# Will this change to a Trainium2 kernel pass its check?

The kernel runs 3 model parts in a row (gemma1b, dsv2, olmo1) on the 8 cores of one Trainium2 chip. It is written with Tile and Bass and kept as a source tree under src/, which a build step joins into one file. The check builds it, runs it in the instruction-level simulator with the race detector on, and compares the outputs with a reference. The source before the change passes.

## The change

~~~diff
--- a/src/phases/last.py
+++ b/src/phases/last.py
@@ -16,33 +16,33 @@
     attend_d.mix(k, 1, 1, 5)
     finish.turn_all_rows(k, 1, (2, 3))
     out.end_scales(k, 0, 6)
-    for j in range(6):
-        up(0, j)
+    up(0, 0), up(0, 1), up(0, 2)
     finish.start(k, 2, 6)
+    up(0, 3)
     finish.end(k, 2, 7)
     attend_d.send(k, 1, [k.m["y0b", 2]])
+    up(0, 4), up(0, 5)
     act_tables.use(k, "silu")
     mlp.silu(k, 0)
     mlp.product(k, 0)
-    up(1, 0)
+    project.prepare(k)
+    finish.turn_rows(k, 2, (4, 5))
     down(0, 0, 1, 2, 3, banks=(5, 6, 7, 5))
     out.w_o(k, 1, 4)
     out.residual(k, 1, 4)
-    project.prepare(k)
     out.send(k, 1, 4)
     k.m["kT free"] = [k.m["up done", 2], k.m["rows", "y0_0"], k.m["rows", "y0_1"]]
     inputs.load_keys(k, 0, [k.m["query", 1, 1], k.m["kn", 1, 1], k.m["d_v", 1]])
     for i in range(3):
         inputs.load_projection(k, i, k.m["down 1", 2])
     inputs.load_keys(k, 1, [k.m["kn", 1, 1], k.m["d_v", 1], k.m["d_out", 1]])
-    up(1, 1)
+    up(1, 0), up(1, 1)
     turn_keys(k, (4, 5), 0, 1)
     up(1, 2), up(1, 3)
     turn_keys(k, (4, 5), 2, 3)
     inputs.load_keys(k, 2, k.m["keys read", 0])
     up(1, 4), up(1, 5)
     mlp.silu(k, 1)
-    finish.turn_rows(k, 2, (4, 5))
     mlp.finish(k, 0, 6)
     project.send(k)
     inputs.load_wo(k, [k.m["y1b", 0, 1], k.m["d_mix", 1].read])
--- a/src/phases/mlp.py
+++ b/src/phases/mlp.py
@@ -5,10 +5,10 @@
 UP = ((0, 2), (1, 3))
 def stream_for_dsv2(k):
     inputs.load_up(k, "w_up", 1, 0, 9, k.m["hT", 0])
+    d_inputs.load_kv(k)
+    d_inputs.load_tiles(k, "w_lift", 0, 4)
     inputs.load_down(k, 0, 3)
     inputs.load_down(k, 3, 7)
-    d_inputs.load_kv(k)
-    d_inputs.load_tiles(k, "w_lift", 0, 4)
     d_inputs.load_tiles(k, "w_q", 0, 16, [k.m["head scale", "q", 1], k.m["xo"]])
 def gemma1b_down(k, g, banks=(0, 1, 2)):
     for c in range(3):
@@ -23,9 +23,10 @@
         12: [lambda: out.late_residual(k, 2, 4, 5)],
         13: [lambda: out.late_residual(k, 3, 4, 5)],
     }.get(n, []) + {
-        11: [lambda: fold.fold_tile(k, "wkv", 0), lambda: fold.fold_tile(k, "wkv", 1)],
-        12: [lambda: fold.fold_tile(k, "wkv", 2)],
-        13: [lambda: fold.fold_tile(k, "wkv", 3)],
+        9: [lambda: fold.fold_tile(k, "wkv", 0)],
+        10: [lambda: fold.fold_tile(k, "wkv", 1)],
+        11: [lambda: fold.fold_tile(k, "wkv", 2)],
+        12: [lambda: fold.fold_tile(k, "wkv", 3)],
     }.get(n, [])
 def late(k, j):
     mlp.late_tile(k, 2, j, UP[j % 2])
~~~

## Review

The diff moves up, finish.turn_rows, project.prepare and the wkv folds, and swaps queue order in mlp.stream_for_dsv2. This look, from the first hunk, reads src/phases/last.py from line 1 to line 75: which modules do these names come from, and what stands around the moved calls?

~~~text
$ cat -n src/phases/last.py | sed -n '1,75p'
1	from src.common import act_tables
2	from src.dsv2 import attend as attend_d
3	from src.dsv2 import mlp, out, rows
4	from src.gemma1b import finish
5	from src.olmo1 import attend, inputs, project
6	from src.olmo1 import out as o_out
7	from src.phases.keys import turn_keys
8	from src.phases.mlp import UP
9	def dsv2_mlp_and_olmo1(k):
10	    up = lambda g, j: mlp.up_tile(k, g, j, UP[j % 2])
11	    def down(g, *quads, banks=(0, 1, 2, 3)):
12	        for n in quads:
13	            mlp.down(k, g, n // 2, n % 2, banks[n], n % 2 == 1)
14	    out.start_scales(k, 0)
15	    attend_d.mix(k, 1, 0, 4)
16	    attend_d.mix(k, 1, 1, 5)
17	    finish.turn_all_rows(k, 1, (2, 3))
18	    out.end_scales(k, 0, 6)
19	    for j in range(6):
20	        up(0, j)
21	    finish.start(k, 2, 6)
22	    finish.end(k, 2, 7)
23	    attend_d.send(k, 1, [k.m["y0b", 2]])
24	    act_tables.use(k, "silu")
25	    mlp.silu(k, 0)
26	    mlp.product(k, 0)
27	    up(1, 0)
28	    down(0, 0, 1, 2, 3, banks=(5, 6, 7, 5))
29	    out.w_o(k, 1, 4)
30	    out.residual(k, 1, 4)
31	    project.prepare(k)
32	    out.send(k, 1, 4)
33	    k.m["kT free"] = [k.m["up done", 2], k.m["rows", "y0_0"], k.m["rows", "y0_1"]]
34	    inputs.load_keys(k, 0, [k.m["query", 1, 1], k.m["kn", 1, 1], k.m["d_v", 1]])
35	    for i in range(3):
36	        inputs.load_projection(k, i, k.m["down 1", 2])
37	    inputs.load_keys(k, 1, [k.m["kn", 1, 1], k.m["d_v", 1], k.m["d_out", 1]])
38	    up(1, 1)
39	    turn_keys(k, (4, 5), 0, 1)
40	    up(1, 2), up(1, 3)
41	    turn_keys(k, (4, 5), 2, 3)
42	    inputs.load_keys(k, 2, k.m["keys read", 0])
43	    up(1, 4), up(1, 5)
44	    mlp.silu(k, 1)
45	    finish.turn_rows(k, 2, (4, 5))
46	    mlp.finish(k, 0, 6)
47	    project.send(k)
48	    inputs.load_wo(k, [k.m["y1b", 0, 1], k.m["d_mix", 1].read])
49	    inputs.load_values(k, 2, k.m["y0 read"])
50	    inputs.load_values(k, 3, ())
51	    mlp.product(k, 1)
52	    out.start_scales(k, 1)
53	    down(1, 0, 1, 2, 3)
54	    finish.send_rows(k)
55	    out.end_scales(k, 1, 5)
56	    act_tables.use(k, "exp")
57	    up(2, 0)
58	    up(2, 1)
59	    turn_keys(k, (6, 7), 4, 5)
60	    project.center(k, 4)
61	    for i in range(3):
62	        project.project(k, i, 5)
63	    project.token_scales(k, 4)
64	    turn_keys(k, (6, 7), 6, 7)
65	    inputs.load_values(k, 1, k.m["keys read", 1])
66	    up(2, 2)
67	    project.rotate(k, 4, 5)
68	    mlp.finish(k, 1, 4)
69	    turn_keys(k, (6, 7), 8, 9, 10, 11)
70	    inputs.load_values(k, 0, k.m["keys read", 2])
71	    rows.rows(k, 0, 5)
72	    for name in ("y0_0", "y0_1", "y0_2", "y1_0"):
73	        k.finished.output(k.sp, name)
74	    attend.scores(k, 0, 96, 4)
75	    up(2, 3)
~~~

The names come from src/gemma1b/finish.py, src/olmo1/project.py and src/dsv2/mlp.py, and finish.turn_rows now stands before the waits lists of line 33. This look follows finish.turn_rows, finish.start and finish.end: which banks, tiles and semaphores do they use?

~~~text
$ cat -n src/gemma1b/finish.py | sed -n '1,75p'
1	from src.common.consts import Batch
2	from src.common.kit import ALU, F32, I32
3	from src.common.norms import squares, token_scale
4	from src.common.ops import act_copy, copy, tt, turn
5	from src.gemma1b.config import EACH, KT
6	from src.gemma1b.mlp import total
7	from src.gemma1b.out import norm_end, norm_room, norm_start, own
8	def start(k, g, bank):
9	    y, ready = total(k, g, bank)
10	    k.banks.free[bank] = norm_start(k, g, y, ready, k.g["g_m2"])
11	def y0_of(k, g):
12	    return k.sb[f"yr_src{g}"][:, 0:9, :]
13	def end(k, g, bank):
14	    sb, y = k.sb, y0_of(k, g)
15	    a = norm_end(k, g, bank)
16	    k.dve.wait(a)
17	    sq, yg = norm_room(k, g)
18	    k.m["y0b", g] = tt(k.dve, y, yg, sb["x1"][:, :, own(g)], ALU.add)
19	    if g < 2:
20	        k.m["y0 sq", g] = squares(k, y, k.m["y0b", g], sq)
21	def send(k, g, bank):
22	    sb, src = k.sb, k.sb[f"yr_src{g}"]
23	    ones = [sb["twos"][:] if kt < 7 else sb["ones"][:] for kt in range(KT)]
24	    ready = [k.m["y0 sq", g], k.m["twos"]]
25	    scale = src.bitcast(F32)[:].rearrange("p a b -> p (a b)")[:, 72:88]
26	    a = token_scale(k, norm_room(k, g)[0], ready, scale, 2048, bank, ones)
27	    k.m["yr", g] = k.exchange.gather(sb[f"yr{g}"].bitcast(I32)[:].rearrange("p r a b -> p r (a b)"), src.bitcast(I32)[:].rearrange("p a b -> p (a b)"),
28	                                      "R p f -> S p R f", after=[a, k.m["y0b", g]])
29	def _turn(k, n, src, out, banks):
30	    done = []
31	    for b, k0, k1 in ((banks[0], 0, 5), (banks[1], 5, 9)):
32	        k.pe.wait(k.banks.free[b])
33	        for kt in range(k0, k1):
34	            t = turn(k, k.banks.turn(b, n, 128, 128 * (kt - k0)), src[:, kt, :], k.c["ident"], mark=kt == k1 - 1)
35	        k.act.wait(t)
36	        e = k.banks.free[b] = act_copy(k, out[:, 128 * k0 : 128 * k1], k.banks.turn(b, n, 128 * (k1 - k0)))
37	        done.append(e)
38	    return done
39	def spread_rows(k, g):
40	    k.pool.wait(k.m["yr", g], k.m["up done", 2], k.pool.last)
41	    out = k.sb[f"y0_side{g}"][:].rearrange("p k (r t) -> p r k t", r=8)
42	    k.m["y0 side", g] = copy(k.pool, out, k.sb[f"yr{g}"][:, :, 0:9, :])
43	def turn_all_rows(k, g, banks):
44	    k.pe.wait(k.m["y0 side", g])
45	    k.act.wait(k.m["up done", 2])
46	    done = _turn(k, 128, k.sb[f"y0_side{g}"], k.sb[f"y0_rows{g}"], banks)
47	    k.m["rows", f"y0_{g}"] = k.stream.load(k.rows[f"y0_{g}"][:, :], k.sb[f"y0_rows{g}"][:], done)
48	def turn_rows(k, g, banks):
49	    sb = k.sb
50	    k.pe.wait(k.m["y0b", g])
51	    done = _turn(k, EACH, y0_of(k, g), sb["y0_tok"], banks)
52	    k.act.wait(done)
53	    batch = Batch(k, k.act, f"y0_own{g}")
54	    batch.load(k.y0_own[:, :], sb["y0_tok"][:])
55	    k.m["y0 read"] = batch.mark()
56	def send_rows(k):
57	    k.m["rows", "y0_2"] = k.exchange.gather(k.rows["y0_2"][:, :, :], k.y0_own[:, :], after=[k.m["y0 read"]])
~~~

finish.py lines 29-55 showed turn_rows writes y0_tok on the Act engine, with PE waits on y0b and bank free and Act waits on the transposes and on its own copies; none of them names a former user of the memory of y0_tok. This look, from line 51, asks: where do y0_tok, wkv and the lift weights lie, and who names them?

~~~text
$ grep -rnE 'y0_tok|wkv|w_lift|y0_own|y0 read|"lift|load_kv|w_kv' src
src/olmo1/project.py:38:    dve.wait(k.m["o_qkv"], k.m["o_scale"], k.m["y0 read"])
src/main.py:11:        "dsv2_w_q": (None, ALL), "dsv2_w_lift": (None, ALL), "dsv2_w_o": (None, ALL), "dsv2_g_m": (ALL,),
src/main.py:26:    k.y0_own = nc.dram_tensor("y0_own", [16, 1152], BF)
src/gemma1b/plan.py:22:    at = row("D", at, ("y0_tok", [16, 1152], BF))
src/gemma1b/finish.py:51:    done = _turn(k, EACH, y0_of(k, g), sb["y0_tok"], banks)
src/gemma1b/finish.py:53:    batch = Batch(k, k.act, f"y0_own{g}")
src/gemma1b/finish.py:54:    batch.load(k.y0_own[:, :], sb["y0_tok"][:])
src/gemma1b/finish.py:55:    k.m["y0 read"] = batch.mark()
src/gemma1b/finish.py:57:    k.m["rows", "y0_2"] = k.exchange.gather(k.rows["y0_2"][:, :, :], k.y0_own[:, :], after=[k.m["y0 read"]])
src/phases/last.py:49:    inputs.load_values(k, 2, k.m["y0 read"])
src/phases/mlp.py:10:    d_inputs.load_kv(k)
src/phases/mlp.py:11:    d_inputs.load_tiles(k, "w_lift", 0, 4)
src/phases/mlp.py:26:        11: [lambda: fold.fold_tile(k, "wkv", 0), lambda: fold.fold_tile(k, "wkv", 1)],
src/phases/mlp.py:27:        12: [lambda: fold.fold_tile(k, "wkv", 2)],
src/phases/mlp.py:28:        13: [lambda: fold.fold_tile(k, "wkv", 3)],
src/phases/mlp.py:42:            fold.fold_tile(k, "wkv", n + 4)
src/phases/mlp.py:45:            fold.fold_tile(k, "wkv", 8)
src/phases/dsv2.py:20:        inputs.load_up(k, "gate", 0, [k.m["y", 0].ready, k.m["x1", 2], k.m["y_attn", 1], k.m["folded", "wkv"]])
src/common/finished.py:15:        rest = [k.sb[n][:] for n in sorted(k.sb.used)] + [b[:] for b in k.banks.f32] + [k.y0_own[:]]
src/dsv2/inputs.py:11:def load_kv(k, after=()):
src/dsv2/inputs.py:13:        e = k.stream.load(k.sb["d_wkv_raw"][:, k0:k1, :], tiles(k.ins["dsv2_w_kv"], k0, k1), after)
src/dsv2/inputs.py:15:            k.m["d_wkv_raw", j] = e
src/dsv2/inputs.py:17:    out = {"w_q": "d_wq_raw", "w_lift": "d_lift", "w_o": "d_wo"}[name]
src/dsv2/project.py:14:        k.pe.wait(k.m["yr", g], k.m["d_wkv"], k.banks.free[bank])
src/dsv2/project.py:16:            t = mm(k, out, sb["d_wkv"][:, kt, first : first + 128], y[:, :, kt, :], kt == 0, kt == YT - 1, mark=kt == YT - 1)
src/dsv2/plan.py:5:    row("C", 0, ("d_wq", [128, 9, 384], BF), ("d_lift", [128, 4, 512], BF), ("d_wo", [128, 16, 256], BF), ("d_wkv", [128, 9, 576], BF))
src/dsv2/plan.py:8:    assert k.sb.at["d_wkv"] + 9 * 576 * 2 <= 29568 and at <= k.sb.at["d_down"] + 5 * 4096
src/dsv2/plan.py:9:    row("A", 0, ("d_wkv_raw", [128, 16, 576], BF))
src/dsv2/fold.py:10:    sb, dve, g, room = k.sb, k.dve, k.g["d_a"], {"wkv": ("fold_kv0", "fold_kv1"), "wq": ("fold", "fold2")}[what][j % 2]
src/dsv2/fold.py:11:    dest, raw, n = sb[f"d_{what}"], sb[f"d_{what}_raw"], {"wkv": 576, "wq": 384}[what]
src/dsv2/fold.py:12:    loaded = [k.m["d_wkv_raw", i] for i in (j, j + 9) if i < 16] if what == "wkv" else k.m["loaded", "d_wq_raw"]
src/dsv2/lift.py:17:        k.m["lifted", g, h] = mm(k, k.banks.acc(bank, 128, 128), w[:, j, h, 0:128], _latents(k, g, j), j == 0, j == 3, mark=j == 3)
src/dsv2/lift.py:28:    k.dve.wait(k.m["lifted", g, h], k.m["lat_r", g])
~~~

The grep placed y0_tok in region row D (src/gemma1b/plan.py line 22) and showed k.m "y0 read" waited on by DVE in src/olmo1/project.py line 38 and set in finish.py line 55. This look asks: which function holds line 38, and what do prepare and send do?

~~~text
$ cat -n src/olmo1/project.py | sed -n '1,62p'
1	from src.common.kit import ALU, BF, F32
2	from src.common.norms import column_sums, over_tiles, over_tokens, squares
3	from src.common.ops import copy, mm, rsqrt, stt, ts, tt
4	def prepare(k):
5	    sb, dve = k.sb, k.dve
6	    temp = sb.tiny("o_rot_t", [128, 128], F32)
7	    dve.wait(k.m["tables"], k.m["gains"])
8	    a = ts(dve, temp[:], k.c["ident"], k.g["cos"], ALU.mult)
9	    dve.wait(a)
10	    k.m["o_rot"] = stt(dve, sb.tiny("o_rot", [128, 128], BF)[:], k.c["swap128"], k.g["sin"], temp[:], ALU.mult, ALU.add)
11	    k.pool.wait(k.pool.last)
12	    k.m["ones_f"] = k.pool.done(k.nc.gpsimd.memset(sb.tiny("ones_f", [128, 1], F32)[:], 1.0))
13	def send(k):
14	    k.m["y1T"] = k.exchange.gather(k.sb["y1T"][:], k.sb["y1b"][:, :, 0:48], "R p m t -> S p R m t", after=[k.m["y1b", 0, 1]])
15	def center(k, bank):
16	    sb, y = k.sb, k.sb["y1T"][:].rearrange("p r m t -> p (r m) t")
17	    mean, t = column_sums(k, bank, [y[:, j, :] for j in range(16)], sb["over2048"][:], [k.m["y1T"], k.m["over2048"]])
18	    k.dve.wait(k.m["y1T"], t)
19	    k.m["o_c"] = k.banks.free[bank] = tt(k.dve, sb["o_c"][:], y, over_tiles(mean, 16), ALU.subtract)
20	    k.dve.wait(k.m["o_c"])
21	    k.m["o_cg"] = tt(k.dve, sb["o_cg"][:], sb["o_c"][:], over_tokens(k.g["o_a"], 48), ALU.mult)
22	    k.m["o_sq"] = squares(k, sb["o_c"][:], k.m["o_c"], sb["o_sq"][:])
23	def project(k, i, bank):
24	    out = k.banks.acc(bank, 128, 288).rearrange("p (t b) -> p t b", t=6)
25	    k.pe.wait(k.m["o_cg"], k.m["o_w", i], k.banks.free[bank] if i == 0 else None)
26	    for part in (2 * i, 2 * i + 1):
27	        for j in range(16):
28	            k.m["o_qkv"] = mm(k, out[:, part, :], k.sb["o_w"][:, i, j, 128 * (part % 2) : 128 * (part % 2) + 128], k.sb["o_cg"][:, j, :], j == 0, j == 15, mark=j == 15)
29	def token_scales(k, bank):
30	    sb = k.sb
31	    scale = sb.tiny("o_scale", [128, 48], F32)
32	    var, t = column_sums(k, bank, [sb["o_sq"][:, j, :] for j in range(16)], sb["over2048"][:], [k.m["o_sq"]])
33	    k.act.wait(t)
34	    k.m["o_scale"] = k.banks.free[bank] = rsqrt(k, scale[:], scale[:], var, 1.0, sb["eps"][:])
35	def rotate(k, bank, qkv_bank):
36	    sb, dve = k.sb, k.dve
37	    qkv = k.banks.acc(qkv_bank, 128, 288).rearrange("p (t b) -> p t b", t=6)
38	    dve.wait(k.m["o_qkv"], k.m["o_scale"], k.m["y0 read"])
39	    a = tt(dve, sb["o_qk"][:], qkv[:, 0:4, :], over_tiles(sb["o_scale"][:], 4), ALU.mult)
40	    k.m["o_vT"] = k.banks.free[qkv_bank] = tt(dve, sb["o_vT"][:].rearrange("p (h b) -> p h b", h=2), qkv[:, 4:6, :], over_tiles(sb["o_scale"][:], 2), ALU.mult)
41	    k.pe.wait(a, k.m["o_rot"], k.banks.free[bank])
42	    rot = k.banks.acc(bank, 128, 192)
43	    t = mm(k, rot, sb["o_rot"][:], sb["o_qk"][:].rearrange("p a b -> p (a b)"), True, True, mark=True)
44	    dve.wait(t)
45	    k.m["o_q"] = copy(dve, sb["o_q"][:], rot[:, 0:96])
46	    dve.wait(k.m["o_q"])
47	    k.m["o_qxk"] = k.banks.free[bank] = tt(dve, sb["o_qxk"][:], sb["o_q"][:], rot[:, 96:192], ALU.mult)
~~~

The same grep pointed to src/dsv2/fold.py lines 10-12 for the scratch and load waits of the moved wkv folds. This look asks: what does fold_tile write, where, and behind which waits?

~~~text
$ cat -n src/dsv2/fold.py | sed -n '1,40p'
1	from src.common.kit import ACT, ALU, BF
2	from src.common.ops import activate, copy, stt, ts, turn
3	def _pairs(out, src, temp):
4	    if out.shape[1] == 576:
5	        return [(out, src, temp)]
6	    by_head = lambda a: a.rearrange("p (h c) -> p h c", h=2)
7	    return [(by_head(out[:, 0:256]), by_head(src)[:, :, 0:128], by_head(temp)[:, :, 0:128]),
8	            (by_head(out[:, 256:384]), by_head(src)[:, :, 128:192], by_head(temp)[:, :, 128:192])]
9	def fold_tile(k, what, j):
10	    sb, dve, g, room = k.sb, k.dve, k.g["d_a"], {"wkv": ("fold_kv0", "fold_kv1"), "wq": ("fold", "fold2")}[what][j % 2]
11	    dest, raw, n = sb[f"d_{what}"], sb[f"d_{what}_raw"], {"wkv": 576, "wq": 384}[what]
12	    loaded = [k.m["d_wkv_raw", i] for i in (j, j + 9) if i < 16] if what == "wkv" else k.m["loaded", "d_wq_raw"]
13	    temp, ready = sb[room][:, 0:n], [loaded, k.m["gains"]]
14	    dve.wait(ready)
15	    if j < 7:
16	        k.act.wait(ready, k.m.get(("folded", room)))
17	        dve.wait(activate(k, temp, raw[:, j + 9, :], ACT.Copy, scale=g[:, j + 9 : j + 10]))
18	    for out, src, t in _pairs(dest[:, j, :], raw[:, j, :], temp):
19	        if j < 7:
20	            a = stt(dve, out, src, g[:, j : j + 1], t, ALU.mult, ALU.add)
21	        else:
22	            a = ts(dve, out, src, g[:, j : j + 1], ALU.mult)
23	    k.m["folded", what] = k.m["folded", room] = k.m[f"d_{what}"] = a
24	def fold_lift(k, j):
25	    k.act.wait(k.m["loaded", "d_lift"], k.m["gains"])
26	    k.m["d_lift"] = activate(k, k.sb["d_lift"][:, j, :], k.sb["d_lift"][:, j, :], ACT.Copy, scale=k.g["d_c"][:, j : j + 1])
27	def _wide(k):
28	    return k.sb["fold"][:].bitcast(BF)[:, 0:512].rearrange("p (a b c d) -> p a b c d", a=2, b=2, c=4)
29	def spread_tables(k):
30	    k.pool.wait(k.m["dsv2_small"])
31	    for at, name in enumerate(("cos", "sin")):
32	        for i in (0, 1):
33	            k.m["wide"] = copy(k.pool, _wide(k)[:, at, i], k.sb[f"d_{name}"][:, i, :].unsqueeze(1).to_broadcast([128, 4, 32]))
34	def turn_tables(k, bank):
35	    wide = _wide(k)
36	    k.pe.wait(k.m["wide"], k.banks.free[bank])
37	    for at in (0, 1):
38	        for i in (0, 1):
39	            src = wide[:, at, i].rearrange("p a b -> p (a b)")
40	            t = turn(k, k.banks.turn(bank, 128, 128, 256 * at + 128 * i), src, k.c["ident"], mark=i == 1)
~~~

project.py line 38 lies in rotate, and prepare writes tiny tiles on DVE and Pool. fold.py lines 14-23 wait on raw loads and gains, with no wait for old contents of d_wkv. From the queue swap, this look asks: what waits do load_kv and load_tiles have?

~~~text
$ cat -n src/dsv2/inputs.py | sed -n '1,50p'
1	from src.common.consts import Batch
2	from src.common.kit import BF
3	from src.common.stream import tiles
4	from src.dsv2.config import FF, HIDDEN, PAD
5	def load_small(k):
6	    batch = Batch(k, k.pool, "dsv2_small")
7	    for name in ("cos", "sin"):
8	        batch.load(k.sb.tiny(f"d_{name}", [128, 2, 32], BF)[:], k.ins[f"dsv2_{name}"].rearrange("(i p) c -> p i c", p=128))
9	    k.m["dsv2_small"] = batch.mark()
10	KV_PARTS = ((0, 4), (9, 13), (4, 9), (13, 16))
11	def load_kv(k, after=()):
12	    for k0, k1 in KV_PARTS:
13	        e = k.stream.load(k.sb["d_wkv_raw"][:, k0:k1, :], tiles(k.ins["dsv2_w_kv"], k0, k1), after)
14	        for j in range(k0, k1):
15	            k.m["d_wkv_raw", j] = e
16	def load_tiles(k, name, k0, k1, after=()):
17	    out = {"w_q": "d_wq_raw", "w_lift": "d_lift", "w_o": "d_wo"}[name]
18	    k.m.setdefault(("loaded", out), []).append(k.stream.load(k.sb[out][:, k0:k1, :], tiles(k.ins[f"dsv2_{name}"], k0, k1), after))
19	def load_up(k, name, k0, after=()):
20	    k1 = k0 + 4
21	    out = k.sb[f"d_{name}"][:, FF * k0 : FF * k1].rearrange("p (k c) -> p k c", c=FF)
22	    k.m.setdefault(f"d_{name}", []).append(k.stream.load(out, tiles(k.ins[f"dsv2_w_{name}"], k0, k1), after))
23	def pad(k, after):
24	    k.pool.wait(after)
25	    for name in ("d_gate", "d_up"):
26	        k.m["d_pad"] = k.pool.done(k.nc.gpsimd.memset(k.sb[name][:, 16 * FF : 16 * FF + PAD], 0.0))
27	def zero_down(k):
28	    for rows in (slice(32, 64), slice(64, 128)):
29	        k.pool.wait(k.pool.last)
30	        k.m["d_down zeros"] = k.pool.done(k.nc.gpsimd.memset(k.sb["d_down"][rows, 5, :], 0.0))
31	def load_down(k, hidden, after):
32	    for j in hidden:
33	        rows = 128 if j < 5 else HIDDEN[5][1]
34	        src = k.ins["dsv2_w_down"][128 * j : 128 * j + rows, :]
35	        k.m.setdefault("d_down", []).append(k.stream.load(k.sb["d_down"][0:rows, j, :], src, [after, k.m["folded", "wq"], k.m["latents", 1], k.m["d_down zeros"]], run=1024))
~~~

The fold lines showed the destination d_wkv and scratch fold_kv0 and fold_kv1 are written without a wait on former tiles there. From the mlp.py hunks, this look asks: at which step n does each fold run, and what else runs in the steps and in the loads?

~~~text
$ cat -n src/phases/mlp.py | sed -n '1,75p'
1	from src.common import act_tables
2	from src.dsv2 import fold
3	from src.dsv2 import inputs as d_inputs
4	from src.gemma1b import attend, finish, inputs, mlp, out
5	UP = ((0, 2), (1, 3))
6	def stream_for_dsv2(k):
7	    inputs.load_up(k, "w_up", 1, 0, 9, k.m["hT", 0])
8	    inputs.load_down(k, 0, 3)
9	    inputs.load_down(k, 3, 7)
10	    d_inputs.load_kv(k)
11	    d_inputs.load_tiles(k, "w_lift", 0, 4)
12	    d_inputs.load_tiles(k, "w_q", 0, 16, [k.m["head scale", "q", 1], k.m["xo"]])
13	def gemma1b_down(k, g, banks=(0, 1, 2)):
14	    for c in range(3):
15	        mlp.down_part(k, g, c, banks[c], c == 1)
16	def beside_up(k, n):
17	    return {
18	        0: [lambda: attend.turn_probs(k, 1, 4), lambda: attend.mix(k, 1, 5)],
19	        1: [lambda: out.partial(k, 1, ((6, 0, 5, False), (7, 5, 4, True)))],
20	        2: [lambda: fold.turn_tables(k, 4)],
21	        9: [lambda: out.late_residual(k, 0, 4, 5)],
22	        11: [lambda: out.late_residual(k, 1, 4, 5)],
23	        12: [lambda: out.late_residual(k, 2, 4, 5)],
24	        13: [lambda: out.late_residual(k, 3, 4, 5)],
25	    }.get(n, []) + {
26	        11: [lambda: fold.fold_tile(k, "wkv", 0), lambda: fold.fold_tile(k, "wkv", 1)],
27	        12: [lambda: fold.fold_tile(k, "wkv", 2)],
28	        13: [lambda: fold.fold_tile(k, "wkv", 3)],
29	    }.get(n, [])
30	def late(k, j):
31	    mlp.late_tile(k, 2, j, UP[j % 2])
32	def gemma1b_mlp(k):
33	    for n, (g, j) in enumerate([(g, j) for js in (range(4), range(4, 7)) for g in (0, 1) for j in js]):
34	        mlp.up_tile(k, g, j, UP[j % 2])
35	        for step in beside_up(k, n):
36	            step()
37	    act_tables.use(k, "exp")
38	    d_inputs.pad(k, [k.m["x1", 2], k.m["y_attn", 1]])
39	    for n, bank in enumerate((4, 5, 6, 7, 4, 5)):
40	        mlp.down_part(k, n // 3, n % 3, bank, n % 3 == 1)
41	        if n < 4:
42	            fold.fold_tile(k, "wkv", n + 4)
43	            fold.fold_lift(k, n)
44	        if n == 3:
45	            fold.fold_tile(k, "wkv", 8)
46	        if n > 2:
47	            fold.fold_tile(k, "wq", n - 3)
48	    d_inputs.zero_down(k)
49	    late(k, 0)
50	    finish.start(k, 0, 7)
51	    fold.fold_tile(k, "wq", 3)
52	    finish.end(k, 0, 4)
53	    late(k, 1)
54	    finish.send(k, 0, 5)
55	    fold.fold_tile(k, "wq", 4)
56	    late(k, 2)
57	    finish.start(k, 1, 6)
58	    fold.fold_tile(k, "wq", 5)
59	    finish.end(k, 1, 7)
60	    fold.fold_tile(k, "wq", 6)
61	    late(k, 3)
62	    finish.send(k, 1, 4)
63	    for j in (7, 8):
64	        fold.fold_tile(k, "wq", j)
65	def late_gelu(k):
66	    act_tables.use(k, "gelu")
67	    mlp.late_gelu(k, 2)
68	    act_tables.use(k, "exp")
~~~

src/gemma1b/plan.py line 22 and src/dsv2/plan.py lines 5 and 9 were named by the earlier grep as row placements. This look asks: what placements stand in src/, with rows and offsets, so that neighbours of y0_tok, d_wkv and d_wkv_raw show?

~~~text
$ grep -rnE 'row\(|assert .*at|def .*row|sb\.at|"fold_kv' src
src/olmo1/plan.py:4:    row("B", 0, ("o_kT", [128, 96, 128], BF), ("o_w", [128, 3, 16, 256], BF))
src/olmo1/plan.py:5:    row("C", 0, ("o_keys", [128, 2, 32, 128], BF))
src/olmo1/plan.py:6:    at = row("C", 0, ("o_v0", [128, 64, 128], BF), ("o_c", [128, 16, 48], BF), ("o_sq", [128, 16, 48], BF), ("o_mix", [128, 8, 2, 48], BF))
src/olmo1/plan.py:7:    assert at <= 22656
src/olmo1/plan.py:8:    row("A", 44160, ("y1T", [128, 8, 2, 48], BF))
src/olmo1/plan.py:9:    row("D", 36864, ("o_v1", [128, 16, 128], BF))
src/olmo1/plan.py:10:    at = row("D", 46272, ("o_v2", [128, 16, 128], BF), ("o_wo", [128, 16, 256], BF))
src/olmo1/plan.py:11:    assert at == 58560
src/olmo1/plan.py:12:    at = row("D", 40960, ("o_e", [96, 128], F32), ("o_p", [96, 128], BF), ("o_pT", [128, 96], BF), ("o_qk", [128, 4, 48], BF),
src/olmo1/plan.py:14:    assert at <= 43712
src/olmo1/plan.py:15:    row("D", 25600, ("o_cg", [128, 16, 48], BF))
src/olmo1/plan.py:16:    row("D", 31232, ("o_s", [128, 96], F32))
src/olmo1/out.py:12:def rows(k, bank):
src/gemma1b/inputs.py:20:def _by_row(k, name):
src/gemma1b/inputs.py:24:    batch.load(*_by_row(k, "w_k"))
src/gemma1b/inputs.py:27:    k.m[name] = k.stream.load(*_by_row(k, name), after)
src/gemma1b/tables.py:6:def _build(k, bank, first, names, sources, rows, tiles, parts):
src/gemma1b/plan.py:6:    row("A", 0, ("x_tok", [128, 3, 1152], BF), ("xT", [128, 9, 384], BF), ("w_k", [128, 9, 256], BF), ("w_v", [128, 9, 256], BF),
src/gemma1b/plan.py:9:    row("B", 0, ("w_gate", [128, KT * FF + PAD], BF), ("w_up", [128, KT * FF + PAD], BF), ("w_down", [128, 7, 1152], BF))
src/gemma1b/plan.py:10:    row("B", 0, *((f"y0_side{g}", [128, KT, 128], BF) for g in (0, 1)), *((f"y0_rows{g}", [128, 1152], BF) for g in (0, 1)))
src/gemma1b/plan.py:11:    row("C", 22656, ("junk", [128, 3, 1152], BF), ("x48", [48, 1152], BF))
src/gemma1b/plan.py:12:    at = row("D", 0, ("mask", [128, 2, 384], BF), ("cos", [128, 3, 128], BF), ("sin", [128, 3, 128], BF), ("head_gains", [1, 512], BF),
src/gemma1b/plan.py:17:    at = row("D", at, ("mixT", [128, 2, 192], BF), ("cos_q", [128, 2, 128], BF), ("sin_q", [128, 2, 128], BF))
src/gemma1b/plan.py:18:    assert at <= 32768
src/gemma1b/plan.py:19:    at = row("D", 32768, ("xo", [128, KT, OWN], BF), ("x1", [128, KT, OWN], F32), ("nsq", [128, KT, OWN], BF), ("yg", [128, KT, OWN], F32))
src/gemma1b/plan.py:21:        at = row("D", at, (f"h_src{g}", [128, KT, EACH], BF), (f"yr_src{g}", [128, KT + 2, EACH], BF))
src/gemma1b/plan.py:22:    at = row("D", at, ("y0_tok", [16, 1152], BF))
src/gemma1b/plan.py:23:    assert at <= 43712
src/gemma1b/plan.py:25:        row("D", BLOCK * g + 4096, (f"y_src{g}", [128, 8, KT, EACH], BF), (f"y_dst{g}", [128, 8, KT, EACH], BF))
src/gemma1b/plan.py:26:    row("D", BLOCK * 2, ("hT2", [128, 8, KT, EACH], BF), ("hid2", [128, 7, 128], BF), ("gate2", [128, 7, 128], BF))
src/gemma1b/plan.py:27:    at = row("D", 43712, *((f"hT{g}", [128, 8, KT, EACH], BF) for g in (0, 1)), *((f"hid{g}", [128, 7, 128], BF) for g in (0, 1)),
src/gemma1b/plan.py:29:    assert at <= 58304
src/gemma1b/finish.py:39:def spread_rows(k, g):
src/gemma1b/finish.py:43:def turn_all_rows(k, g, banks):
src/gemma1b/finish.py:48:def turn_rows(k, g, banks):
src/gemma1b/finish.py:56:def send_rows(k):
src/gemma1b/qkv.py:28:def _rows(what, i):
src/common/arena.py:16:        assert at % 32 == 0 and at + size <= room, (name, zone, at, size, room)
src/common/arena.py:27:    def row(self, zone, at, *items):
src/common/ops.py:27:def rowmax(k, out, a):
(69 lines in all)
~~~

inputs.py line 13 gives load_kv no wait of its own, mlp.py shows wkv folds 0-3 at steps 11-13, which the diff moves to steps 9-12, and the placement grep, whose list was cut, showed junk at C 22656. This look asks: which dsv2 tiles share row D with y0_tok, and where is fold_kv0?

~~~text
$ cat -n src/dsv2/plan.py | sed -n '1,50p'
1	from src.common.kit import BF, F32
2	from src.dsv2.config import FF, GROUPS, PAD
3	def place(k):
4	    row = k.sb.row
5	    row("C", 0, ("d_wq", [128, 9, 384], BF), ("d_lift", [128, 4, 512], BF), ("d_wo", [128, 16, 256], BF), ("d_wkv", [128, 9, 576], BF))
6	    row("C", 22656, ("d_down", [128, 6, 2048], BF))
7	    at = row("C", 29568, ("d_wq_raw", [128, 16, 384], BF))
8	    assert k.sb.at["d_wkv"] + 9 * 576 * 2 <= 29568 and at <= k.sb.at["d_down"] + 5 * 4096
9	    row("A", 0, ("d_wkv_raw", [128, 16, 576], BF))
10	    row("A", 0, ("d_gate", [128, 16 * FF + PAD], BF), ("d_up", [128, 16 * FF + PAD], BF))
11	    at = row("D", 43712, *((f"yr{h}", [128, 8, 11, 16], BF) for h in (0, 1)),
12	             *((f"kvT{h}", [128, 4, 128], BF) for h in (0, 1)), *((f"k_raw{h}", [128, 128], BF) for h in (0, 1)))
13	    at = row("D", at + 256, ("qn", [128, 2, 256], BF), ("q_raw", [128, 256], BF), ("q_rot", [128, 256], BF), ("d_t1", [128, 128], F32),
14	        ("d_t2", [128, 128], F32), ("d_cosT", [128, 256], BF), ("d_sinT", [128, 256], BF), ("d_mix_src", [128, 2, 128], BF),
15	        ("k_rot", [128, 256], BF), ("kn", [128, 2, 256], BF), ("fold", [128, 384], F32))
16	    assert k.sb.at["fold"] == 58304 and at <= 60096
17	    row("D", 56768, ("fold2", [128, 384], F32))
18	    for i, place_ in enumerate((0, 8704)):
19	        row("D", place_, (f"fold_kv{i}", [128, 576], F32))
20	    row("D", 60096, ("x2", [128, 2, 256], F32))
21	    row("D", 0, ("lat_sq0", [128, 4, 128], BF), ("lat_r0", [128, 128], F32), ("d_prob0", [128, 2, 128], F32), ("d_probn0", [128, 2, 128], BF),
22	        ("d_probT0", [128, 2, 128], BF), ("d_v", [128, 2, 256], BF), ("d_mix0", [128, 8, 2, 128], BF))
23	    row("D", 8704, ("lat_sq1", [128, 4, 128], BF), ("lat_r1", [128, 128], F32), ("d_probn1", [128, 2, 256], BF), ("d_probT1", [128, 2, 256], BF))
24	    row("D", 13312, ("d_mix1", [128, 8, 2, 128], BF))
25	    row("D", 17408, ("xg1", [128, 8, 258], BF))
26	    row("D", 0, ("d_prob1", [128, 2, 256], F32))
27	    row("D", 27136, ("xg0", [128, 8, 258], BF), ("xg_src", [128, 2, 258], BF))
28	    row("D", 12288, ("x2_sq", [128, 2, 256], BF))
29	    row("D", 0, ("r2", [128, 256], F32), ("d_a", [128, 6, 128], BF))
30	    row("D", 3584, ("y1_tok", [128, 2, 256], BF), *((f"d_hid{g}", [128, 6, n], BF) for g, (_, n) in enumerate(GROUPS)), ("y1b", [128, 2, 256], BF))
31	    row("D", 8704, *((f"d_y_src{g}", [128, 8, 2, n], BF) for g, (_, n) in enumerate(GROUPS)))
32	    for g, place_ in enumerate((58560, 43712, 32768)):
33	        row("D", place_, (f"d_y_dst{g}", [128, 8, 2, GROUPS[g][1]], BF))
~~~

The placement grep also pointed to src/gemma1b/plan.py lines 6-29, where x_tok, xT and w_k share row A with d_wkv_raw, and junk and x48 share row C. This look asks: what is the full list with extents there?

~~~text
$ cat -n src/gemma1b/plan.py | sed -n '1,35p'
1	from src.common.kit import BF, F32
2	from src.gemma1b.config import EACH, FF, GROUPS, KT, OWN, PAD
3	BLOCK = 8704
4	def place(k):
5	    row = k.sb.row
6	    row("A", 0, ("x_tok", [128, 3, 1152], BF), ("xT", [128, 9, 384], BF), ("w_k", [128, 9, 256], BF), ("w_v", [128, 9, 256], BF),
7	        ("w_q", [128, 9, 256], BF), ("w_o", [128, 2, 1152], BF),
8	        *((f"w_{way}{a}", [128, 8, 9, 16 - 8 * a], BF) for way in ("src", "dst") for a in (0, 1)))
9	    row("B", 0, ("w_gate", [128, KT * FF + PAD], BF), ("w_up", [128, KT * FF + PAD], BF), ("w_down", [128, 7, 1152], BF))
10	    row("B", 0, *((f"y0_side{g}", [128, KT, 128], BF) for g in (0, 1)), *((f"y0_rows{g}", [128, 1152], BF) for g in (0, 1)))
11	    row("C", 22656, ("junk", [128, 3, 1152], BF), ("x48", [48, 1152], BF))
12	    at = row("D", 0, ("mask", [128, 2, 384], BF), ("cos", [128, 3, 128], BF), ("sin", [128, 3, 128], BF), ("head_gains", [1, 512], BF),
13	             ("ck", [128, 3, 256], F32), ("sk", [128, 3, 256], F32), ("cq", [128, 2, 256], F32), ("sq", [128, 2, 256], F32),
14	             ("kT", [128, 2, 384], BF), ("qT", [128, 2, 192], BF), ("v", [128, 3, 256], BF), ("t1", [128, 2, 256], F32),
15	             ("t2", [128, 2, 256], F32), ("kr", [128, 2, 256], BF), ("prob", [128, 2, 384], F32), ("probn", [128, 2, 384], BF),
16	             ("probT", [128, 3, 192], BF))
17	    at = row("D", at, ("mixT", [128, 2, 192], BF), ("cos_q", [128, 2, 128], BF), ("sin_q", [128, 2, 128], BF))
18	    assert at <= 32768
19	    at = row("D", 32768, ("xo", [128, KT, OWN], BF), ("x1", [128, KT, OWN], F32), ("nsq", [128, KT, OWN], BF), ("yg", [128, KT, OWN], F32))
20	    for g in range(GROUPS):
21	        at = row("D", at, (f"h_src{g}", [128, KT, EACH], BF), (f"yr_src{g}", [128, KT + 2, EACH], BF))
22	    at = row("D", at, ("y0_tok", [16, 1152], BF))
23	    assert at <= 43712
24	    for g in range(GROUPS):
25	        row("D", BLOCK * g + 4096, (f"y_src{g}", [128, 8, KT, EACH], BF), (f"y_dst{g}", [128, 8, KT, EACH], BF))
26	    row("D", BLOCK * 2, ("hT2", [128, 8, KT, EACH], BF), ("hid2", [128, 7, 128], BF), ("gate2", [128, 7, 128], BF))
27	    at = row("D", 43712, *((f"hT{g}", [128, 8, KT, EACH], BF) for g in (0, 1)), *((f"hid{g}", [128, 7, 128], BF) for g in (0, 1)),
28	             ("act1", [128, 2, 128], BF))
29	    assert at <= 58304
~~~

The plans showed A 0-18432 (16*576*2) of d_wkv_raw over x_tok, xT and w_k; fold_kv0 over mask and cos; fold_kv1 over sk and cq; d_wkv over junk. Who reads these, and what waits stand on hT and load_down?

~~~text
$ grep -rnE 'x_tok|"xT"|"(w_k|junk|mask|sk|cq)"|m\["hT"|stream\.load|def load_(down|up)|free up|gemma1b_mlp|stream_for_dsv2|last\(k|dsv2_mlp_and' src
src/olmo1/inputs.py:6:    k.m["keys", chunk] = k.stream.load(k.sb["o_keys"][:, chunk % PLACES], _slots(k.ins["olmo1_k_past"], CHUNK * chunk, CHUNK), after)
src/olmo1/inputs.py:8:    k.m["o_w", i] = k.stream.load(k.sb["o_w"][:, i], tiles(k.ins[f"olmo1_w_{'qkv'[i]}"], 0, 16), after)
src/olmo1/inputs.py:12:    k.m.setdefault("o_v", []).append(k.stream.load(out, _slots(k.ins["olmo1_v_past"], first, count), after))
src/olmo1/inputs.py:14:    k.m["o_wo"] = k.stream.load(k.sb["o_wo"][:], tiles(k.ins["olmo1_w_o"], 0, 16), after)
src/gemma1b/inputs.py:16:        batch.load(k.sb["x_tok"][:, i, :], x[:, i, :])
src/gemma1b/inputs.py:19:    k.m["x"].append(k.stream.load(k.sb["x_tok"][:, 2, :], k.ins["gemma1b_x"][256:384, :]))
src/gemma1b/inputs.py:23:    batch = Batch(k, k.act, "w_k")
src/gemma1b/inputs.py:24:    batch.load(*_by_row(k, "w_k"))
src/gemma1b/inputs.py:25:    k.m["w_k"] = batch.mark()
src/gemma1b/inputs.py:27:    k.m[name] = k.stream.load(*_by_row(k, name), after)
src/gemma1b/inputs.py:35:    k.m["x48"] = [k.stream.load(x48[16 * g : 16 * g + 16, :], x[bass.ds(k.sp_pid * 16 + 128 * g, 16), :]) for g in range(GROUPS)]
src/gemma1b/inputs.py:37:    k.m["w_o"] = k.stream.load(k.sb["w_o"][:], tiles(k.ins["gemma1b_w_o"], 0, 2))
src/gemma1b/inputs.py:38:def load_up(k, name, part, k0, k1, after=()):
src/gemma1b/inputs.py:41:    k.m.setdefault((name, part), []).append(k.stream.load(out, tiles(k.ins[f"gemma1b_{name}"], k0, k1)[:, :, c0:c1], after))
src/gemma1b/inputs.py:42:def load_down(k, k0, k1, after=()):
src/gemma1b/inputs.py:45:        k.m.setdefault("w_down", []).append(k.stream.load(k.sb["w_down"][:, k0:full, :], tiles(down, k0, full), after))
src/gemma1b/inputs.py:47:        k.m.setdefault("w_down", []).append(k.stream.load(k.sb["w_down"][0:n, 6, :], down[768:864, :], after))
src/gemma1b/inputs.py:65:    c.load(k.sb["mask"][:, 0:1, 0:256], mask[0:128, own, 0:256])
src/gemma1b/inputs.py:66:    c.load(k.sb["mask"][0:64, 1:2, :], mask[128:192, own, :])
src/gemma1b/inputs.py:67:    k.m["mask"] = c.mark()
src/gemma1b/tables.py:17:    k.m["table", "k"] = _build(k, bank, 0, ("ck", "sk"), ("cos", "sin"), slice(0, 128), slice(0, 3), [part])
src/gemma1b/tables.py:20:    k.m["table", "q", i] = _build(k, bank, 256, ("cq", "sq"), ("cos_q", "sin_q"), slice(0, (128, 64)[i]), slice(i, i + 1), range(4))
src/gemma1b/mlp.py:7:        pe.wait(k.m["hT", g], k.m[w, int(j > 3)], k.m["pad"], k.banks.free[bank])
src/gemma1b/mlp.py:20:        k.pe.wait(k.m["hT", g], k.banks.free[bank])
src/gemma1b/turn_x.py:12:        t = turn(k, k.banks.turn(b, 128, 128, 128 * i), k.sb["x_tok"][:, i, bass.ds(kt, 128, step=KT)], k.c["ident"], mark=i == 1)
src/gemma1b/turn_x.py:13:    out, src, gain = k.sb["xT"][:, kt, 0:256], k.banks.turn(b, 128, 256), k.g["g_a"][:, kt : kt + 1]
src/gemma1b/turn_x.py:18:    k.m.setdefault("xT", []).append(e)
src/gemma1b/turn_x.py:24:        k.m["rest", n] = turn(k, k.banks.turn(bank, 128, 128, 128 * (kt - 4 * n)), k.sb["x_tok"][:, 2, bass.ds(kt, 128, step=KT)],
src/gemma1b/turn_x.py:30:        e = activate(k, k.sb["xT"][:, kt, 256:384], src, ACT.Copy, scale=gain)
src/gemma1b/turn_x.py:40:    k.m["x_ssq", i] = activate(k, sb["junk"][:, i, :], sb["x_tok"][:, i, :], ACT.Square, accum=sb["x_ssq"][:, i : i + 1])
src/gemma1b/plan.py:6:    row("A", 0, ("x_tok", [128, 3, 1152], BF), ("xT", [128, 9, 384], BF), ("w_k", [128, 9, 256], BF), ("w_v", [128, 9, 256], BF),
src/gemma1b/plan.py:11:    row("C", 22656, ("junk", [128, 3, 1152], BF), ("x48", [48, 1152], BF))
src/gemma1b/plan.py:12:    at = row("D", 0, ("mask", [128, 2, 384], BF), ("cos", [128, 3, 128], BF), ("sin", [128, 3, 128], BF), ("head_gains", [1, 512], BF),
src/gemma1b/plan.py:13:             ("ck", [128, 3, 256], F32), ("sk", [128, 3, 256], F32), ("cq", [128, 2, 256], F32), ("sq", [128, 2, 256], F32),
src/gemma1b/finish.py:47:    k.m["rows", f"y0_{g}"] = k.stream.load(k.rows[f"y0_{g}"][:, :], k.sb[f"y0_rows{g}"][:], done)
src/gemma1b/attend.py:8:    k.pe.wait(k.m["kT"][0 : BLOCKS[a]], k.m["qT"][a], k.m["mask"], k.banks.free[bank])
src/gemma1b/attend.py:10:    mm(k, s, k.c["ident"][0:n, 0:n], sb["mask"][0:n, a, 0:keys], True, False)
src/gemma1b/qkv.py:9:        x = k.sb["xT"][:, kt, bass.ds(k.pe_parity + 256 * i, n, step=2)]
src/gemma1b/qkv.py:11:        x = k.sb["xT"][:, kt, 128 * i : 128 * i + 128]
src/gemma1b/qkv.py:14:    k.pe.wait(k.m["xT"][kt], k.m["w_k"], [k.banks.free[BANK["k", i]] for i in range(2)])
(58 lines in all)
~~~

load_kv and load_tiles pass through k.stream.load in src/dsv2/inputs.py lines 13 and 18, whose import names src/common/stream.py. This look asks: how does the stream divide loads over queues and semaphores, and does a wait in one hold up the next?

~~~text
$ cat -n src/common/stream.py | sed -n '1,70p'
1	from src.common.lanes import Mark
2	def tiles(dram, k0, k1, p=128):
3	    return dram[p * k0 : p * k1, :].rearrange("(k p) c -> p k c", p=p)
4	class Stream:
5	    def __init__(self, k, depth=16):
6	        self.k, self.depth, self.count = k, depth, 0
7	        self.ring = [k.tc.alloc_semaphore(f"stream{i}") for i in range(depth)]
8	    def load(self, out, in_, after=(), run=None):
9	        sp = self.k.sp
10	        sp.wait(after)
11	        turn, slot = divmod(self.count, self.depth)
12	        self.count += 1
13	        if turn:
14	            sp.wait(Mark(self.ring[slot], 16 * turn))
15	        sp.eng.dma_start(out=out, in_=in_, **({"max_dma_last_dim": run} if run else {})).then_inc(self.ring[slot], 16)
16	        return Mark(self.ring[slot], 16 * (turn + 1))
~~~

stream.py lines 5-15 showed all stream loads leave in program order on SP through a ring of 16 semaphores. The grep showed readers of x_tok, xT and mask, but was cut at 40 lines; readers of w_k, sk and cq stay partly unseen.

## Verdict

1. The change puts load_kv and w_lift ahead of load_down, folds wkv 0-3 at steps 9-12, and moves up, turn_rows and prepare in last.py.
2. Queue: load_kv has no wait of its own, but load_up with hT 0 (phases/mlp.py:7) still stands ahead on SP. gemma1b load_down was called without a wait, so the swap removes only ring waits (stream.py:8-15).
3. Folds: fold_tile waits on its own raw parts, the gains and its scratch (fold.py:12-17). fold_kv0 covers mask and cos. PE waits on hT of group 1 from step 4 (gemma1b/mlp.py:7), which likely follows the mask read (attend.py:10). Other readers of sk, cq and junk were not all seen; open, likely early.
4. y0_tok lies at D 39872-42176 (32768 + 5184 + 3*640, plus 2304; plan.py:19-22). o_v1 and o_qk overlap it. SP waits on y0 read for load_values 2 at last.py:49; rotate waits at project.py:38. Both still follow turn_rows.
5. Banks: turn_rows waits on free 4 and 5 and on y0b 2 (finish.py:32, 50), which finish.end makes earlier, so no cycle shows. Whether w_o and down wait on free was not read; open, likely they do.
6. prepare needs tables and gains and writes its own tiny tiles. The weightiest risk is step 3, and it likely holds.

Forecast: passes.

## The check

~~~text
tile_stack_gemma1b_dsv2_olmo1.py: 47 modules, 1899 lines
Relative error of output 0 in the simulator: 5.175e-03
Relative error of output 1 in the simulator: 6.809e-03
Relative error of output 2 in the simulator: 7.753e-03
1 passed
~~~

## What the pass rests on

The check confirmed that the changed kernel passes, without showing why. The PE waits around turn_rows were left partly unread. This look follows mlp.up_tile from last.py: does a wait in it already put PE behind the DVE write of y0b 2?

~~~text
$ cat -n src/dsv2/mlp.py | sed -n '1,60p'
1	from src.common.kit import ACT, ALU
2	from src.common.ops import act_copy, activate, copy, mm, tt
3	from src.dsv2.config import FF, GROUPS, HIDDEN, half
4	def _product(k, g, j, w, bank):
5	    (_, n), (h, c0), h0 = GROUPS[g], half(g), HIDDEN[j][0]
6	    k.pe.wait(k.m["d_pad"], k.m[w], k.m["xg", h], k.banks.free[bank])
7	    for kt in range(16):
8	        t = mm(k, k.banks.acc(bank, 128, n), k.sb[w][:, FF * kt + h0 : FF * kt + h0 + 128], k.sb[f"xg{h}"][:, kt // 2, 128 * (kt % 2) + c0 : 128 * (kt % 2) + c0 + n],
9	               kt == 0, kt == 15, mark=kt == 15)
10	    return t
11	def zero_rows(k):
12	    for g in range(3):
13	        for rows in (slice(32, 64), slice(64, 128)):
14	            k.pool.wait(k.pool.last)
15	            k.m["d_zeros"] = k.pool.done(k.nc.gpsimd.memset(k.sb[f"d_hid{g}"][rows, 5, :], 0.0))
16	def _a(k, g):
17	    c0 = half(g)[1]
18	    return k.sb["d_a"][:, :, c0 : c0 + GROUPS[g][1]]
19	def up_tile(k, g, j, banks):
20	    sb, (c0, n), size = k.sb, GROUPS[g], HIDDEN[j][1]
21	    for w, bank, out in (("d_gate", banks[0], _a(k, g)), ("d_up", banks[1], sb[f"d_hid{g}"])):
22	        t = _product(k, g, j, w, bank)
23	        k.dve.wait(t, k.m["r2", half(g)[0]], k.m["d_hid", 1] if g == 2 else None, k.m["d_zeros"])
24	        k.m["d_ab", g] = k.banks.free[bank] = tt(k.dve, out[0:size, j, 0:n], k.banks.acc(bank, size, n), sb["r2"][0:size, c0 : c0 + n], ALU.mult)
25	def _parts(j0, j1):
26	    return [(slice(0, 128), slice(j0, min(j1, 5)))] * (j0 < 5) + [(slice(0, HIDDEN[-1][1]), slice(5, 6))] * (j1 == 6)
27	def silu(k, g, j0=0, j1=6):
28	    k.act.wait(k.m["d_ab", g])
29	    for rows, tiles in _parts(j0, j1):
30	        a = _a(k, g)[rows, tiles, :]
31	        k.m["d_silu", g] = activate(k, a, a, ACT.Silu)
32	def product(k, g, j0=0, j1=6):
33	    k.dve.wait(k.m["d_silu", g])
34	    for rows, tiles in _parts(j0, j1):
35	        hid = k.sb[f"d_hid{g}"][rows, tiles, :]
36	        k.m["d_hid", g] = tt(k.dve, hid, _a(k, g)[rows, tiles, :], hid, ALU.mult)
37	def down(k, g, i, quad, bank, on_act):
38	    sb, n, src = k.sb, GROUPS[g][1], k.sb[f"d_y_src{g}"]
39	    y = k.banks.acc(bank, 128, 4 * n).rearrange("p (s t) -> p s t", s=4)
40	    k.pe.wait(k.m["d_down"], k.m["d_hid", g], k.banks.free[bank])
41	    for s in range(4):
42	        m = 2 * (4 * quad + s) + i
43	        for j in range(6):
44	            t = mm(k, y[:, s, :], sb["d_down"][:, j, 128 * m : 128 * m + 128], sb[f"d_hid{g}"][:, j, :], j == 0, j == 5, mark=j == 5)
45	    lane = k.act if on_act else k.dve
46	    lane.wait(t)
47	    out = src[:, 4 * quad : 4 * quad + 4, i, :]
48	    e = k.banks.free[bank] = act_copy(k, out, y) if on_act else copy(k.dve, out, y)
49	    k.m["d_y part", g, i, quad] = e
50	    dst = sb[f"d_y_dst{g}"]
51	    if quad and g == 2:
52	        k.m["d_y", g, i] = k.exchange.scatter(dst[:, :, i, :], src[:, :, i, :], "R p S t -> S p R t", after=[k.m["d_y part", g, i, b] for b in (0, 1)])
53	    elif quad and i:
54	        parts = [k.m["d_y part", g, a, b] for a in (0, 1) for b in (0, 1)]
55	        k.m["d_y", g, 0] = k.m["d_y", g, 1] = k.exchange.scatter(dst[:], src[:], "R p S i t -> S p R i t", after=parts)
56	def finish(k, g, bank, tiles=(0, 1)):
57	    sb, (c0, n), count = k.sb, GROUPS[g], len(tiles)
58	    y, tile_ = k.banks.acc(bank, 128, count * n), slice(tiles[0], tiles[-1] + 1)
59	    k.pe.wait([k.m["d_y", g, i] for i in tiles], k.banks.free[bank])
60	    for r in range(8):
~~~

finish.py line 50 holds the PE wait for y0b, and line 18 its DVE mark. This look, from those lines, asks: which lines of src/ name y0b, and where is a send or pe.wait that could give the same order?

~~~text
$ grep -rnE '"y0b"|def (send|mix|total|norm_end|norm_start)\(' src
src/olmo1/project.py:13:def send(k):
src/olmo1/attend.py:48:def mix(k, part, bank):
src/gemma1b/mlp.py:60:def total(k, g, bank):
src/gemma1b/finish.py:18:    k.m["y0b", g] = tt(k.dve, y, yg, sb["x1"][:, :, own(g)], ALU.add)
src/gemma1b/finish.py:20:        k.m["y0 sq", g] = squares(k, y, k.m["y0b", g], sq)
src/gemma1b/finish.py:21:def send(k, g, bank):
src/gemma1b/finish.py:28:                                      "R p f -> S p R f", after=[a, k.m["y0b", g]])
src/gemma1b/finish.py:50:    k.pe.wait(k.m["y0b", g])
src/gemma1b/attend.py:25:def mix(k, a, bank):
src/gemma1b/out.py:36:def norm_start(k, g, y, ready, gain):
src/gemma1b/out.py:42:def norm_end(k, g, bank):
src/gemma1b/out.py:79:def send(k, g, after=()):
src/phases/last.py:23:    attend_d.send(k, 1, [k.m["y0b", 2]])
src/dsv2/attend.py:23:def mix(k, g, h, bank):
src/dsv2/attend.py:30:def send(k, g, after=()):
src/dsv2/out.py:27:def send(k, g, bank):
src/dsv2/out.py:34:    before = [k.m["y0b", 2]] if g else []
~~~

The attend_d.send call at last.py carries y0b 2 as an after list, and stands ahead of turn_rows. This look asks: does send in src/dsv2/attend.py make PE wait?

~~~text
$ cat -n src/dsv2/attend.py | sed -n '1,80p'
1	from src.common.ops import act_copy, copy, mm, turn
2	from src.common.softmax import row_softmax
3	from src.dsv2.config import SCALE
4	def scores(k, g, h, bank):
5	    sb, rot, keys, q = k.sb, slice(64 * h, 64 * h + 64), 128 * (g + 1), slice(128 * g, 128 * g + 128)
6	    k.pe.wait([(k.m["kn", i, h], k.m["k_rot", i]) for i in range(g + 1)], k.m["query", g, h], k.m["q_rot", g], k.banks.free[bank])
7	    s = k.banks.acc(bank, 128, keys)
8	    mm(k, s, sb["qn"][:, h, q], sb["kn"][:, h, 0:keys], True, False)
9	    mm(k, s, sb["q_rot"][rot, q], sb["k_rot"][rot, 0:keys], False, False)
10	    t = mm(k, s[:, keys - 128 : keys], k.c["ident"], k.c["tri"], False, True, mark=True)
11	    k.m["d_scores", g, h] = (s, t, sb[f"d_prob{g}"][:, h, :], sb[f"d_probn{g}"][:, h, :])
12	def softmax(k, g, banks):
13	    done, reads = row_softmax(k, f"d{g}", [k.m["d_scores", g, 0], k.m["d_scores", g, 1]], SCALE)
14	    for h in (0, 1):
15	        k.m["d_prob", g, h], k.banks.free[banks[h]] = done[h], reads[h]
16	def turn_probs(k, g, h, bank):
17	    sb = k.sb
18	    k.pe.wait(k.m["d_prob", g, h], k.banks.free[bank])
19	    for b in range(g + 1):
20	        t = turn(k, k.banks.turn(bank, 128, 128, 128 * b), sb[f"d_probn{g}"][:, h, 128 * b : 128 * b + 128], k.c["ident"], mark=b == g)
21	    k.dve.wait(t)
22	    k.m["d_probT", g, h] = k.banks.free[bank] = copy(k.dve, sb[f"d_probT{g}"][:, h, :], k.banks.turn(bank, 128, 128 * (g + 1)))
23	def mix(k, g, h, bank):
24	    sb, out = k.sb, k.banks.acc(bank, 128, 128)
25	    k.pe.wait(k.m["d_probT", g, h], [k.m["d_v", i] for i in range(g + 1)], k.banks.free[bank])
26	    for b in range(g + 1):
27	        t = mm(k, out, sb["d_v"][:, b, 128 * h : 128 * h + 128], sb[f"d_probT{g}"][:, h, 128 * b : 128 * b + 128], b == 0, b == g, mark=b == g)
28	    k.act.wait(t, k.m["d_mix", 0].read if g else None)
29	    k.m["d_mix_src", g] = k.banks.free[bank] = act_copy(k, sb["d_mix_src"][:, h, :], out)
30	def send(k, g, after=()):
31	    k.m["d_mix", g] = k.exchange.gather(k.sb[f"d_mix{g}"][:], k.sb["d_mix_src"][:], "R p h t -> S p R h t", after=[k.m["d_mix_src", g], *after])
~~~

dsv2/mlp.py lines 6 and 24 make PE wait on bank marks that DVE sets in up_tile. Those of up(0, 2) and up(0, 3) come before finish.end. attend.py line 31 passes y0b to the gather; the lines read show no PE wait there. Does turn_rows fail without its y0b wait?

finish.py:50 makes PE wait until DVE has written y0b 2 into yr_src2 at line 18. The change moves these transposes ahead of down(0), shortly behind finish.end. The PE work ahead of them, up(0, 4) and up(0, 5), waits on d_pad, weights, xg and the bank reads of up(0, 2) and up(0, 3); DVE does those reads before that write. Banks 4 and 5 were freed by earlier reads of attend_d.mix. Without the wait nothing seen orders the PE read of yr_src2 after the DVE write, so the race detector should report a race on these bytes.

~~~diff
--- a/src/gemma1b/finish.py
+++ b/src/gemma1b/finish.py
@@ -47,7 +47,6 @@
     k.m["rows", f"y0_{g}"] = k.stream.load(k.rows[f"y0_{g}"][:, :], k.sb[f"y0_rows{g}"][:], done)
 def turn_rows(k, g, banks):
     sb = k.sb
-    k.pe.wait(k.m["y0b", g])
     done = _turn(k, EACH, y0_of(k, g), sb["y0_tok"], banks)
     k.act.wait(done)
     batch = Batch(k, k.act, f"y0_own{g}")
~~~

Data race: the detector should report RaceCondition between the PE transpose read of yr_src2 in _turn, finish.py line 34, and the DVE add that writes it at line 18.

~~~text
tile_stack_gemma1b_dsv2_olmo1.py: 47 modules, 1898 lines
E   concourse.bass_interp.WorkerRaceCondition: Worker process crashed during simulation: 1 (exit code 1), 2 (exit code 1), 3 (exit code 1), 4 (exit code 1), 5 (exit code 1), 6 (exit code 1), 7 (exit code 1), 8 (exit code 1)
E   Worker 1 raised bass_rust.RaceCondition: Single-core race (core 0)
E   READ(timed_kernel/yr_src2_142) without proper synchronization with prior op WRITE(timed_kernel/yr_src2_142) which is DVE instruction #211, but this READ is only synchronized with DVE instructions through #209.
E   Prior Instruction I-2702 : DVE TensorTensor wait:S[lane_dve]>=210 out=[dt.bfloat16@timed_kernel/yr_src2_142_set:[[176, 128], [1, 144]]] in=[dt.float32@timed_kernel/yg_136_set+32:[[432, 128], [48, 9], [1, 16]], dt.float32@timed_kernel/x1_134_set+32:[[432, 128], [48, 9], [1, 16]]] op=AluOpType.add  update:S[lane_dve]++1 layer=timed_kernel
E   Current Instruction I-2798 :  PE Matmult out=[dt.bfloat16@bank4_set:[[1024, 16], [1, 128]]] in=[dt.bfloat16@timed_kernel/ident_248_set:[[128, 128], [1, 128]], dt.bfloat16@timed_kernel/yr_src2_142_set:[[176, 128], [1, 16]]] start_tensor_calc=True stop_tensor_calc=True is_transpose=True tile_size=(128, 32) tile_position=(0, 0)  layer=timed_kernel
E   Prior WRITE AP: PhysicalAccessPattern(ap=[[176, 128], [1, 144]], offset=0, dtype=dt.bfloat16, dynamic_ap_info=None, memref='timed_kernel/yr_src2_142', memsetref='timed_kernel/yr_src2_142_set', shape_register=None, bass_ap=None)
E   Current READ AP: PhysicalAccessPattern(ap=[[176, 128], [1, 16]], offset=0, dtype=dt.bfloat16, dynamic_ap_info=None, memref='timed_kernel/yr_src2_142', memsetref='timed_kernel/yr_src2_142_set', shape_register=None, bass_ap=None)
E   Shadow view of prior WRITE:1570
E   Shadow view of current READ:1609
E   Prior Instruction Traceback:
E     File "test_sim_stack_gemma1b_dsv2_olmo1.py", line 1161, in test_tile_stack_gemma1b_dsv2_olmo1
E       _rtest()
E     File "test_sim_stack_gemma1b_dsv2_olmo1.py", line 867, in test_tile_stack_gemma1b_dsv2_olmo1
E       _ret = tile_stack_gemma1b_dsv2_olmo1_kernel(tc, ins, outs)
E     File "src/main.py:29, in tile_stack_gemma1b_dsv2_olmo1_kernel
E       schedule__run(k)
E     File "src/schedule.py:7, in schedule__run
E       phases_last__dsv2_mlp_and_olmo1(k)
E     File "src/phases/last.py:22, in phases_last__dsv2_mlp_and_olmo1
E       gemma1b_finish__end(k, 2, 7)
E     File "src/gemma1b/finish.py:18, in gemma1b_finish__end
E       k.m["y0b", g] = common_ops__tt(k.dve, y, yg, sb["x1"][:, :, gemma1b_out__own(g)], common_kit__ALU.add)
E     File "src/common/ops.py:14, in common_ops__tt
E       return lane.done(lane.eng.tensor_tensor(out=out, in0=a, in1=b, op=op))
E   Current Instruction Traceback:
E     File "test_sim_stack_gemma1b_dsv2_olmo1.py", line 1161, in test_tile_stack_gemma1b_dsv2_olmo1
E       _rtest()
E     File "test_sim_stack_gemma1b_dsv2_olmo1.py", line 867, in test_tile_stack_gemma1b_dsv2_olmo1
E       _ret = tile_stack_gemma1b_dsv2_olmo1_kernel(tc, ins, outs)
E     File "src/main.py:29, in tile_stack_gemma1b_dsv2_olmo1_kernel
E       schedule__run(k)
E     File "src/schedule.py:7, in schedule__run
E       phases_last__dsv2_mlp_and_olmo1(k)
E     File "src/phases/last.py:29, in phases_last__dsv2_mlp_and_olmo1
E       gemma1b_finish__turn_rows(k, 2, (4, 5))
E     File "src/gemma1b/finish.py:50, in gemma1b_finish__turn_rows
E       done = gemma1b_finish___turn(k, gemma1b_config__EACH, gemma1b_finish__y0_of(k, g), sb["y0_tok"], banks)
E     File "src/gemma1b/finish.py:34, in gemma1b_finish___turn
E       t = common_ops__turn(k, k.banks.turn(b, n, 128, 128 * (kt - k0)), src[:, kt, :], k.c["ident"], mark=kt == k1 - 1)
E     File "src/common/ops.py:6, in common_ops__turn
E       inst = k.nc.tensor.transpose(out, in_, ident)
E   caused by RuntimeError: in instruction I-2798: OpDebugInfo(OpDebugInfoData { op_name: None, tensorizer_id: None, filename: Some("tile_stack_gemma1b_dsv2_olmo1.py"), lineno: Some(288), bass_funcname: Some("common_ops__turn"), kernel_name: Some("test_tile_stack_gemma1b_dsv2_olmo1:timed_kernel"), 
E   (The other workers' errors are in this exception's `raised`, and on stderr.)
1 failed
~~~

## Why

In the changed src/phases/last.py, finish.turn_rows stands before down(0) and still after finish.end. The PE wait on y0b 2 at src/gemma1b/finish.py:50 puts the transposes of yr_src2 behind the DVE add at line 18. With that wait removed from the changed kernel, the run ended in RaceCondition: the PE read was synchronized with DVE only through #209, while the add is #211. With the wait, the check passed. The runs do not isolate the other moves, among them the queue swap, the earlier wkv folds, the reordered up calls and the earlier project.prepare. In these runs the transposes of yr_src2 held with the PE wait on the mark of the add that writes it, and raced in the changed order without that wait.

Read before the verdict: src/phases/last.py:1-75, src/gemma1b/finish.py:1-75, src/olmo1/project.py:1-62, src/dsv2/fold.py:1-40, src/dsv2/inputs.py:1-50, src/phases/mlp.py:1-75, src/dsv2/plan.py:1-50, src/gemma1b/plan.py:1-35, src/common/stream.py:1-70.
